# Will this change to a Trainium2 kernel pass its check?

The kernel runs 3 model parts in a row (loftr, citri, dsdec) on the 8 cores of one Trainium2 chip. It is written with Tile and Bass and kept as a source tree under src/, which a build step joins into one file. The check builds it, runs it in the instruction-level simulator with the race detector on, and compares the outputs with a reference. The source before the change passes.

## The change

~~~diff
--- a/src/citri/pair.py
+++ b/src/citri/pair.py
@@ -1,9 +1,9 @@
 from src.common import exchange
 from src.common.sections import solo
 HALF = 16
-def norm(k):
-    with solo(k, "pair", k.a.h3[:], k.a.h3p[:]):
-        exchange.to_partner(k, ((k.mark.h3, 1),), k.a.h3p[:], k.a.h3[:], k.pair.h3, k.pair.credit)
+def norm(k, more, *tensors):
+    with solo(k, "pair", k.a.h3[:], k.a.h3p[:], *tensors):
+        exchange.to_partner(k, ((k.mark.h3, 1),), k.a.h3p[:], k.a.h3[:], k.pair.h3, k.pair.credit, more)
         k.nc.gpsimd.nop().then_inc(k.mark.pair, 1)
     k.tc.no_sync_barrier()
 def parts(k, n):
--- a/src/common/exchange.py
+++ b/src/common/exchange.py
@@ -9,7 +9,7 @@
             cc.wait_inc(recv, inc, acquire=[dst])
         return cc.last_trigger
 GATHER = dict(repeat="R p f -> S p R f")
-def to_partner(k, ready, dst, src, there, credit=None):
+def to_partner(k, ready, dst, src, there, credit=None, more=None):
     pool = k.nc.gpsimd
     for arm in pool.switch_core_id(n=CHIP_ARMS):
         other = target(arm, arm.logical % 8 ^ 1)
@@ -19,4 +19,6 @@
         pool.remote_dma(dst, src, remote_sem=there, local_sem=k.sent.pair, **other)
         if credit:
             pool.remote_sem_update(remote_sem=credit, local_sem=k.sent.pair, **other)
+        if more:
+            more(arm)
 
--- a/src/common/kernel.py
+++ b/src/common/kernel.py
@@ -7,7 +7,7 @@
 RING = 8
 SMALL = "gains taps citri dsdec edge x0 x1 loftr keys values issued latent bdown"
 SECTIONS = "state dense pair gate attend project mlp final"
-MARKS = "state gate kvs qs mixs os hid3 pair y0 rows0 y0r y1r h3 parts rows1 y1 out0 out1 out2 out3"
+MARKS = "state gate kvs qs mixs os hid3 pair y0 y0r y1r h3 parts rows1 y1 out0 out1 out2 out3"
 ROWS = "y0 y1 fs"
 class Kernel:
     def __init__(self, tc, ins, outs):
--- a/src/common/rows.py
+++ b/src/common/rows.py
@@ -3,18 +3,19 @@
 def keep(k, places, own):
     for dst, src in places[0]:
         k.nc.sync.dma_start(out=dst, in_=src).then_inc(own, 16)
+def arm_sends(k, arm, places, far, sent, ready=()):
+    pool, rank = k.nc.gpsimd, arm.logical % 8
+    if rank:
+        for sem, value in ready:
+            pool.wait_ge(sem, value)
+        for dst, src in places[rank]:
+            pool.remote_dma(dst, src, remote_sem=far, local_sem=sent, **target(arm, 0))
+        pool.nop().then_inc(far, arrivals(len(places[rank])))
 def send(k, places, far, sent, ready=(), ends=()):
-    pool = k.nc.gpsimd
-    for arm in pool.switch_core_id(n=CHIP_ARMS):
-        rank = arm.logical % 8
-        if rank:
-            for sem, value in ready:
-                pool.wait_ge(sem, value)
-            for dst, src in places[rank]:
-                pool.remote_dma(dst, src, remote_sem=far, local_sem=sent, **target(arm, 0))
-            pool.nop().then_inc(far, arrivals(len(places[rank])))
-            for sem, count in ends:
-                pool.wait_ge(sem, engines(arm) * count)
+    for arm in k.nc.gpsimd.switch_core_id(n=CHIP_ARMS):
+        arm_sends(k, arm, places, far, sent, ready)
+        for sem, count in ends if arm.logical % 8 else ():
+            k.nc.gpsimd.wait_ge(sem, engines(arm) * count)
 def landed(k, every, far, count, own, mark):
     sp = k.nc.sync
     sp.clobber_nop([sp.lower_ap(every[:, :])])
--- a/src/schedule.py
+++ b/src/schedule.py
@@ -44,7 +44,7 @@
     return wait, lambda n: cache.copied(k, n, b, (bank,), before[0], alone=True)
 def second(k, n):
     a = k.a
-    with section(k, "dense", "0123", plan1.DENSE + plan2.DENSE, ("h3", 1, "h3 wuk", "4567"), ("y0r", 3, "y0r")):
+    with section(k, "dense", "0123", plan1.DENSE + plan2.DENSE, ("h3", 1, "wuk", "4567"), ("y0r", 3, "y0r h3")):
         stream.behind(k, 1)
         n = vectors.columns(k, n)
         n = mlp.bias(k, n)
@@ -79,7 +79,7 @@
     k.tc.no_sync_barrier()
     return n, [u.act - 3 + b for b in range(4)]
 def half(k, n, free):
-    with section(k, "pair", "0123", plan2.PAIR, ("gate", 3, "e2s hid2 wup wgate", "4567")):
+    with section(k, "pair", "0123", plan2.PAIR, ("gate", 3, "e2s hid2 wup wgate psend", "4567")):
         stream.behind(k, 2)
         load3.latent(k)
         n = vectors.pad(k, n, k.a.wgate)
@@ -97,7 +97,7 @@
     return n
 def third(k, n):
     a = k.a
-    with section(k, "gate", "01234567", plan3.GATE, ("kvs", 1, "kvs"), ("qs", 2, "qs"), ("y1r", 1, "y1r")):
+    with section(k, "gate", "01234567", plan3.GATE, ("kvs", 1, "kvs"), ("qs", 2, "qs y1r")):
         stream.behind(k, 3)
         stream.run(k, plan3.WUV, load3.third(k))
         n = down.own(k, n, range(6))
@@ -150,11 +150,7 @@
     state.gather(k)
     stream.release(k)
     n, free = second(k, n)
-    with solo(k, "rows0", k.y0[:, :], a.y0r[:]):
-        rows.send(k, out.places(k, k.y0), k.far.y0, k.sent.y0)
-        k.nc.gpsimd.nop().then_inc(k.mark.rows0, 1)
-    k.tc.no_sync_barrier()
-    pair.norm(k)
+    pair.norm(k, lambda arm: rows.arm_sends(k, arm, out.places(k, k.y0), k.far.y0, k.sent.y0), k.y0[:, :], a.y0r[:])
     stream.release(k)
     n = half(k, n, free)
     gate.gather(k)
@@ -165,7 +161,7 @@
     (n,) = got
     stream.release(k)
     with solo(k, "rows1", k.y1[:, :], a.y1r[:]):
-        rows.send(k, out2.places(k, k.y1), k.far.y1, k.sent.y1)
+        rows.send(k, out2.places(k, k.y1), k.far.y1, k.sent.y1, ((k.mark.y1r, 1),))
         k.nc.gpsimd.nop().then_inc(k.mark.rows1, 1)
     k.tc.no_sync_barrier()
     with solo(k, "y0", k.y0[:, :], a.y0r[:]):
~~~

## Review

The change moves the y0 send into the pair block, drops mark rows0, and alters which marks cover h3, y0r and y1r. Which lines of src/ name rows0, y0r, y1r, h3, h3p or psend, and so show the readers and writers concerned?

~~~text
$ grep -rnE 'rows0|y0r|y1r|h3|psend' src
src/citri/down.py:46:        nc.scalar.activation(out=a.psend[:, o, :], in_=out, func=AF.Identity, bias=a.vc2[:, at:at + 1]).then_inc(k.act, 1)
src/citri/norm.py:23:    return norms.scale(k, n, a.c2, a.rs3[:], a.h3, 128, a.vc2, [VEC["g_a"] + b for b in ORDER])
src/citri/norm.py:27:    k.nc.vector.tensor_copy(k.a.h3[:, :, 128].rearrange("p (q h) -> p q h", h=2), bias).then_inc(k.dve, 1)
src/citri/plan.py:6:    "ident brow pat y0o gb2 h3p psend vc2 wdown wsq ysb wuk wukT wkv lat5 latT5 "
src/citri/up.py:9:    x, j, width = (a.h3, 0, 129) if own else (a.h3p, 1, 128)
src/citri/up.py:11:        nc.tensor.wait_ge(k.pair.h3, HALF)
src/citri/out.py:8:    nc.scalar.copy(a.y1r[:], a.bf(6)).then_inc(mark, 1)
src/citri/out.py:11:    return [[(every[96 + 116 * r:212 + 116 * r, :], k.a.y1r[0:116, :]), (every[12 * r:12 * r + 12, :], k.a.y1r[116:128, :])] for r in range(8)]
src/citri/pair.py:5:    with solo(k, "pair", k.a.h3[:], k.a.h3p[:]):
src/citri/pair.py:6:        exchange.to_partner(k, ((k.mark.h3, 1),), k.a.h3p[:], k.a.h3[:], k.pair.h3, k.pair.credit)
src/citri/pair.py:10:    with solo(k, "parts", k.a.psend[:], k.a.precv[:]):
src/citri/pair.py:11:        exchange.to_partner(k, ((k.pair.credit, HALF), (k.act, n.act)), k.a.precv[:], k.a.psend[:], k.pair.parts)
src/schedule.py:47:    with section(k, "dense", "0123", plan1.DENSE + plan2.DENSE, ("h3", 1, "h3 wuk", "4567"), ("y0r", 3, "y0r")):
src/schedule.py:70:        n = conv.run(k, n, ready, lambda n: out.copy(k, out.turn(k, n), n.pe + 1, k.mark.y0r))
src/schedule.py:75:        k.nc.vector.nop().then_inc(k.mark.h3, 1)
src/schedule.py:100:    with section(k, "gate", "01234567", plan3.GATE, ("kvs", 1, "kvs"), ("qs", 2, "qs"), ("y1r", 1, "y1r")):
src/schedule.py:114:        n = out2.turn(k, n, g.dve, k.mark.y1r)
src/schedule.py:153:    with solo(k, "rows0", k.y0[:, :], a.y0r[:]):
src/schedule.py:155:        k.nc.gpsimd.nop().then_inc(k.mark.rows0, 1)
src/schedule.py:167:    with solo(k, "rows1", k.y1[:, :], a.y1r[:]):
src/schedule.py:171:    with solo(k, "y0", k.y0[:, :], a.y0r[:]):
src/schedule.py:176:    with solo(k, "y1", k.y1[:, :], a.y1r[:]):
src/common/arena.py:27:KEEP = [("y0c", [128, 4, 182], BF), ("y0o", [128, 4, 128], BF), ("y0r", [128, 2, 512], BF)]
src/common/arena.py:30:    ("h3", [128, 8, 129], BF), ("gb2", [128, 8], F32), ("h3p", [128, 8, 129], BF),
src/common/arena.py:33:    ("y1T", [128, 8, 128], BF), ("y1r", [128, 1024], BF),
src/common/arena.py:42:PSEND = [("psend", [128, 8, 128], BF)]
src/common/arena.py:74:    put("psend", spots["c2"][0], PSEND, 2048)
src/common/kernel.py:10:MARKS = "state gate kvs qs mixs os hid3 pair y0 rows0 y0r y1r h3 parts rows1 y1 out0 out1 out2 out3"
src/common/kernel.py:23:        self.pair = sems("pair", "credit h3 parts", fresh=True)
src/loftr/out.py:13:        k.nc.vector.tensor_copy(k.a.y0r[row:row + m, min(i, 1), :], k.a.bf(bank)[:m, at:at + 512]).then_inc(mark, 1)
src/loftr/out.py:16:    return [[(every[96 + 116 * r:212 + 116 * r, :], k.a.y0r[0:116, 0, :]), (every[12 * r:12 * r + 12, :], k.a.y0r[32:44, 1, :]),
src/loftr/out.py:17:               (every[1024 + 32 * r:1056 + 32 * r, :], k.a.y0r[0:32, 1, :])] for r in range(8)]
~~~

The matches put the y0r copies in src/loftr/out.py line 13 and sections at lines 47 and 100 of src/schedule.py. In what order do the sections and marks stand in src/schedule.py, and which section lists y0r or h3?

~~~text
$ cat -n src/schedule.py | sed -n '1,80p'
1	from src.citri import conv, down, gate, pair, up
2	from src.citri import load as load2
3	from src.citri import norm as norm2
4	from src.citri import out as out2
5	from src.citri import plan as plan2
6	from src.common import consts, rows, stream
7	from src.common.kernel import START
8	from src.common.sections import close, section, solo
9	from src.dsdec import cache, context, final, latent, scores, vectors, weights
10	from src.dsdec import down as down3
11	from src.dsdec import load as load3
12	from src.dsdec import mlp as mlp3
13	from src.dsdec import oproj as oproj3
14	from src.dsdec import plan as plan3
15	from src.dsdec import query as query3
16	from src.loftr import kv, load, mlp, norm, oproj, out, query, state
17	from src.loftr import plan as plan1
18	def first(k):
19	    with section(k, "state", "01234567", plan1.STATE, ("state", 4, "ssend")):
20	        load.start(k)
21	        n = consts.fixed(k, START)
22	        k.nc.tensor.wait_ge(k.dve, 1)
23	        consts.warm(k, 3, 60)
24	        n, ready = norm.run(k, n)
25	        n = p = kv.project(k, n, ready)
26	        consts.warm(k, 5, 12)
27	        n = kv.counts(k, n)
28	        n = kv.activate(k, n, p.pe)
29	        n = kv.state(k, n, k.mark.state)
30	        n = query.project(k, n)
31	        n = cache.latents(k, n, 0, ((2, 3, 0), (6, 7, 0)))
32	        n = load2.taps(k, n)
33	        n = load2.columns(k, n)
34	        n = load.columns(k, n)
35	        n = consts.means(k, n)
36	        n = state.blank(k, n)
37	        close(k, n, "state")
38	    return n
39	def between(k, b, bank):
40	    before = []
41	    def wait(n):
42	        before.append(n.pe)
43	        return cache.turned(k, n, b, (bank,))
44	    return wait, lambda n: cache.copied(k, n, b, (bank,), before[0], alone=True)
45	def second(k, n):
46	    a = k.a
47	    with section(k, "dense", "0123", plan1.DENSE + plan2.DENSE, ("h3", 1, "h3 wuk", "4567"), ("y0r", 3, "y0r")):
48	        stream.behind(k, 1)
49	        n = vectors.columns(k, n)
50	        n = mlp.bias(k, n)
51	        n = norm2.bias(k, n)
52	        n = conv.diagonals(k, n, range(8))
53	        n = down.begin(k, n)
54	        stream.run(k, plan3.LAT[2], [load3.cache(k, 2)])
55	        stream.run(k, plan1.WO, load.weights(k, "w_o"))
56	        stream.run(k, plan3.LAT[3], [*(load3.cache(k, b) for b in range(3, 6)), load3.keys(k)])
57	        n = cache.latents(k, n, 2, ((1, 6, 0),))
58	        consts.warm(k, 5, 16)
59	        n = state.total(k, n)
60	        n = query.mix(k, n)
61	        n = o = oproj.run(k, n)
62	        n = mlp.norm(k, n, *between(k, 3, (3, 4, 0, 0)))
63	        n = mlp.up(k, n)
64	        n = vectors.turn(k, n)
65	        n = mlp.down(k, n)
66	        stream.run(k, plan1.WMUP, load.weights(k, "w_mup", "w_mdown"))
67	        stream.run(k, plan2.WUP, load2.second(k, o.pe))
68	        down.bias(k)
69	        n, ready = conv.edges(k, n)
70	        n = conv.run(k, n, ready, lambda n: out.copy(k, out.turn(k, n), n.pe + 1, k.mark.y0r))
71	        c = n.pe
72	        n = vectors.blank(k, n)
73	        n = norm2.run(k, n, c, *between(k, 4, (4, 5, 0, 0)))
74	        k.nc.vector.wait_ge(k.dve, n.dve)
75	        k.nc.vector.nop().then_inc(k.mark.h3, 1)
76	        n = u = up.run(k, n, True)
77	        stream.run(k, plan3.WQ, load3.second(k, c))
78	        close(k, n, "dense")
79	    k.tc.no_sync_barrier()
80	    return n, [u.act - 3 + b for b in range(4)]
~~~

The matches after line 80 of src/schedule.py include the gate section at line 100, the rows0 block at line 153, and the rows1, y0 and y1 blocks at lines 167 to 176. In what order do the gate section, the rows0 block and the pair block stand?

~~~text
$ cat -n src/schedule.py | sed -n '80,159p'
80	    return n, [u.act - 3 + b for b in range(4)]
81	def half(k, n, free):
82	    with section(k, "pair", "0123", plan2.PAIR, ("gate", 3, "e2s hid2 wup wgate", "4567")):
83	        stream.behind(k, 2)
84	        load3.latent(k)
85	        n = vectors.pad(k, n, k.a.wgate)
86	        n = cache.keys(k, n, 4)
87	        n = cache.latents(k, n, 5, ((6, 7, 0),))
88	        before = n.act
89	        n = up.run(k, n, False, free, down.rows(k, n, before))
90	        n = n._replace(pe=n.pe + 1)
91	        n = gate.sums(k, n, k.mark.gate)
92	        m, act = n, n.act
93	        n = down.partial(k, n, range(1), act)
94	        n = gate.squeeze(k, n, k.mark.gate)
95	        n = down.partial(k, n, range(1, 8), act)
96	        close(k, n, "pair")
97	    return n
98	def third(k, n):
99	    a = k.a
100	    with section(k, "gate", "01234567", plan3.GATE, ("kvs", 1, "kvs"), ("qs", 2, "qs"), ("y1r", 1, "y1r")):
101	        stream.behind(k, 3)
102	        stream.run(k, plan3.WUV, load3.third(k))
103	        n = down.own(k, n, range(6))
104	        n = gate.excite(k, n)
105	        n = w = down.own(k, n, range(6, 8))
106	        n = gate.forward(k, n)
107	        n = f = query3.norm(k, n)
108	        n = h = down.scaled(k, n, w.pe)
109	        n = query3.project(k, n, f, k.mark.kvs)
110	        n = query3.absorb(k, n, k.mark.qs)
111	        k.nc.tensor.wait_ge(k.mark.qs, 2)
112	        n = g = down.gated(k, n, h.act)
113	        n = cache.rotary(k, n, (1, 2, 3))
114	        n = out2.turn(k, n, g.dve, k.mark.y1r)
115	        close(k, n, "gate")
116	    return n
117	def fourth(k, n):
118	    with section(k, "attend", "0123456", plan3.ATTEND, ("mixs", 1, "mixs")):
119	        stream.behind(k, 4)
120	        stream.run(k, plan3.WO, load3.fourth(k))
121	        n = p = scores.pack(k, n)
122	        n = final.blank(k, n)
123	        n = vectors.pad(k, n, k.a.wupg)
124	        k.nc.tensor.wait_ge(k.act, p.act)
125	        k.nc.tensor.wait_ge(k.dve, p.dve)
126	        n = u = scores.past(k, n, 0, range(5))
127	        n = latent.norm(k, n)
128	        n = scores.past(k, n, 1, range(2))
129	        n = m = weights.maximum(k, n._replace(dve=n.dve), 0, u.pe)
130	        n = r = latent.rotary(k, n, m.dve - 3)
131	        n = e = weights.powers(k, n, 0, m.dve)
132	        n = scores.new(k, n, r.dve)
133	        n = v = scores.past(k, n, 1, range(2, 5))
134	        n = q = weights.late(k, n, 0, n.dve)
135	        n = x = weights.maximum(k, n, 1, v.pe)
136	        n = f = weights.factors(k, n, 0, q.act)
137	        n = weights.powers(k, n, 1, x.dve)
138	        n = z = weights.late(k, n, 1, x.dve)
139	        n = weights.turn(k, n, 0, f.dve)
140	        n = g = weights.factors(k, n, 1, z.act)
141	        n = weights.turn(k, n, 1, g.dve)
142	        n = context.context(k, n)
143	        n = context.mix(k, n, k.mark.mixs)
144	        consts.warm(k, 3, 24)
145	        close(k, n, "attend")
146	    return n
147	def run(k):
148	    a = k.a
149	    n = first(k)
150	    state.gather(k)
151	    stream.release(k)
152	    n, free = second(k, n)
153	    with solo(k, "rows0", k.y0[:, :], a.y0r[:]):
154	        rows.send(k, out.places(k, k.y0), k.far.y0, k.sent.y0)
155	        k.nc.gpsimd.nop().then_inc(k.mark.rows0, 1)
156	    k.tc.no_sync_barrier()
157	    pair.norm(k)
158	    stream.release(k)
159	    n = half(k, n, free)
~~~

The dense section marks y0r three times and h3 once, before up.run and the section's close; the pair block replaces two blocks after it; y1r's mark comes after qs's. What does a section's tuple of mark, count, names and banks do, and how does solo order its tensors?

~~~text
$ cat -n src/common/sections.py | sed -n '1,80p'
1	CLOSERS = 4
2	def section(k, name, banks, names, *ready):
3	    done = {(getattr(k.fin, name), CLOSERS): k.a.pick(names, banks)} | {(getattr(k.mark, m), value): k.a.pick(*what) for m, value, *what in ready}
4	    return k.tc.tile_critical(name=name, done=done)
5	def solo(k, mark, *tensors):
6	    return k.tc.tile_critical(name=mark, done={(getattr(k.mark, mark), 1): list(tensors)})
7	def close(k, n, name):
8	    for engine, sem, count in ((k.nc.tensor, k.pe, n.pe), (k.nc.scalar, k.act, n.act), (k.nc.vector, k.dve, n.dve), (k.nc.gpsimd, k.pool, n.pool)):
9	        engine.wait_ge(sem, count)
10	        engine.nop().then_inc(getattr(k.fin, name), 1)
~~~

Lines 153 to 157 of src/schedule.py show the rows0 block followed by the pair block in the old code. What blocks follow from line 159 on, and which use k.far.y0, k.mark.y0 and rows1?

~~~text
$ cat -n src/schedule.py | sed -n '157,215p'
157	    pair.norm(k)
158	    stream.release(k)
159	    n = half(k, n, free)
160	    gate.gather(k)
161	    stream.release(k)
162	    pair.parts(k, n)
163	    got = []
164	    query3.scatter(k, lambda: got.append(third(k, n)))
165	    (n,) = got
166	    stream.release(k)
167	    with solo(k, "rows1", k.y1[:, :], a.y1r[:]):
168	        rows.send(k, out2.places(k, k.y1), k.far.y1, k.sent.y1)
169	        k.nc.gpsimd.nop().then_inc(k.mark.rows1, 1)
170	    k.tc.no_sync_barrier()
171	    with solo(k, "y0", k.y0[:, :], a.y0r[:]):
172	        rows.keep(k, out.places(k, k.y0), k.own.y0)
173	        rows.landed(k, k.y0, k.far.y0, 3, (k.own.y0, 48), k.mark.y0)
174	    rows.store(k, k.y0[:, :], k.outs[0][:, :])
175	    n = fourth(k, n)
176	    with solo(k, "y1", k.y1[:, :], a.y1r[:]):
177	        rows.keep(k, out2.places(k, k.y1), k.own.y1)
178	        rows.landed(k, k.y1, k.far.y1, 2, (k.own.y1, 32), k.mark.y1)
179	    sent = oproj3.gather_mix(k)
180	    rows.store(k, k.y1[0:512, :], k.outs[1][0:512, :], sent)
181	    with section(k, "project", "34", plan3.PROJECT, ("os", 1, "os")):
182	        n = oproj3.oproj(k, n, k.mark.os)
183	        consts.warm(k, 3, 32)
184	        close(k, n, "project")
185	    oproj3.gather_o(k)
186	    stream.release(k)
187	    with section(k, "mlp", "2356", plan3.MLP, ("hid3", 1, "hid3")):
188	        stream.behind(k, 5)
189	        stream.run(k, plan3.WDOWN, load3.sixth(k))
190	        n = mlp3.norm(k, n)
191	        n = mlp3.gate(k, n, k.mark.hid3)
192	        consts.warm(k, 6, 24)
193	        close(k, n, "mlp")
194	    sent = mlp3.gather_hidden(k)
195	    rows.store(k, k.y1[512:1024, :], k.outs[1][512:1024, :], sent)
196	    with section(k, "final", "01234", plan3.FINAL, *((f"out{q}", 1, f"y2r{q}") for q in range(4))):
197	        n = d = down3.down(k, n)
198	        final.send(k, d)
199	        k.nc.gpsimd.wait_ge(k.sent.pair, 48)
200	        consts.warm(k, 1, 30)
201	        n = final.total(k, n)
202	        close(k, n, "final")
203	    for q in range(4):
204	        (k.nc.sync if q % 2 else k.nc.scalar).dma_start(out=k.outs[2][:, q * 512:q * 512 + 512], in_=k.a.y2r[q][:])
~~~

The diff adds a call of more(arm) at the end of to_partner's loop over arms. What does src/common/exchange.py wait for, send and increment in that loop?

~~~text
$ cat -n src/common/exchange.py | sed -n '1,40p'
1	from src.common.cores import CHIP_ARMS, engines, target
2	EVERY = [list(range(8))]
3	def broadcast(tc, *moves, before=None):
4	    with tc.collective(replica_groups=EVERY, shared_outs=[dst for dst, _, _ in moves], sems=len(moves)) as cc:
5	        if before:
6	            before()
7	        incs = [cc.remote_dma_broadcast_einops(dst, src, remote_sem=recv, **pattern) for (dst, src, pattern), recv in zip(moves, cc.sems)]
8	        for (dst, _, _), recv, inc in zip(moves, cc.sems, incs):
9	            cc.wait_inc(recv, inc, acquire=[dst])
10	        return cc.last_trigger
11	GATHER = dict(repeat="R p f -> S p R f")
12	def to_partner(k, ready, dst, src, there, credit=None):
13	    pool = k.nc.gpsimd
14	    for arm in pool.switch_core_id(n=CHIP_ARMS):
15	        other = target(arm, arm.logical % 8 ^ 1)
16	        assert engines(arm, arm.logical % 8 ^ 1) == 16
17	        for sem, value in ready:
18	            pool.wait_ge(sem, value)
19	        pool.remote_dma(dst, src, remote_sem=there, local_sem=k.sent.pair, **other)
20	        if credit:
21	            pool.remote_sem_update(remote_sem=credit, local_sem=k.sent.pair, **other)
~~~

The arena places psend at the spot of c2. What are the full lists of DENSE and PAIR in src/citri/plan.py, and do they contain h3, y0r or y1r?

~~~text
$ cat -n src/citri/plan.py | sed -n '1,20p'
1	WUP, WDOWN, WSQ, WEX = 11, 13, 14, 15
2	DENSE = (
3	    "ones10 vc2 diag wup wdown wsq wex vr3 vc3 csb cs turn ub mu2 c2 c2q rs3 gb2 hid2 pat wq3 rot lat2 lat3 lat4 lat5 latT2 qs qpad whose "
4	)
5	PAIR = (
6	    "ident brow pat y0o gb2 h3p psend vc2 wdown wsq ysb wuk wukT wkv lat5 latT5 "
7	)
~~~

The blocks hand a dictionary named done to tile_critical, whose meaning decides what an entry waits for. PAIR in src/citri/plan.py keeps psend while the changed gate tuple adds it, so psend stands in two sets. Which pages in docs/ state what done= requires and does in a tile_critical?

~~~text
$ grep -rnE 'done=|done =|tile_critical' docs
(library or docs, not printed)
~~~

The grep in docs/ pointed to docs/trainium-docs/programming-models/02-tile.md lines 118 to 160 for done=, where a tile listed under several keys is finished at all of them. What does a later section wait for?

~~~text
$ cat -n docs/trainium-docs/programming-models/02-tile.md | sed -n '116,166p'
(library or docs, not printed)
~~~

Line 153 of that page showed that, where a section has done=, code after it that depends on what the body did with a listed tile is held by Tile until the value given for the tile is reached, so y1r counts as finished at mark qs 2. In the source, keep for y1 stands behind the loads of fourth, and on rank 0 nothing read so far waits for y1r. Which loads and credits does fourth have in src/dsdec/load.py?

~~~text
$ grep -rnE 'def |credits|k\.(pe|act|dve|pool|mark|fin)|return|a\.w|sync' src/dsdec/load.py
1:def cache(k, b):
2:    return k.a.lat[b][:], k.ins["dsdec_lat_past"][b].rearrange("(p j) c -> p j c", p=128), ()
3:def columns_of(k, tile, name):
4:    return tile[:, :, 0:352], k.ins["dsdec_w_" + name].rearrange("(b p) c -> p b c", p=128), ()
5:def values(k, b):
6:    return k.a.wuv[b][:], k.ins["dsdec_w_uv"].rearrange("(b p) h e -> p b (h e)", p=128)[:, b], ()
7:def keys(k):
8:    return k.a.wuk[:], k.ins["dsdec_w_uk"].rearrange("(b p) h e -> p b h e", p=128), ()
9:def second(k, conv):
10:    return [(k.a.wq3[:], k.ins["dsdec_w_q"].rearrange("(b p) c -> p b c", p=128), ((k.pe, conv),)),
12:def latent(k):
13:    k.nc.sync.dma_start(out=k.a.wkv[:], in_=k.ins["dsdec_w_kv"].rearrange("(b p) c -> p b c", p=128)).then_inc(k.small.latent, 16)
14:def third(k):
15:    return [*(values(k, b) for b in range(4)), columns_of(k, k.a.wgate, "gate")]
16:def fourth(k):
17:    return [(k.a.wo3[:], k.ins["dsdec_w_o"].rearrange("(b p) c -> p b c", p=128), ()), columns_of(k, k.a.wupg, "up")]
18:def sixth(k):
20:    t = k.a.wdown3[:].rearrange("p (r o) c -> p r o c", o=3)
21:    return [*((t[:, :, o, :], w[128 * o:128 * o + 128], ()) for o in range(2)), (t[0:96, :, 2, :], w[256:352], ())]
~~~

fourth in src/dsdec/load.py loads wo3 and wupg on sync with no credits. Line 8 of src/citri/out.py increments y1r's mark and not k.act, so close of the gate section need not cover it. Which pages in docs/ describe the race detector and the completion order of instructions on one engine?

~~~text
$ grep -rnE '[Rr]ace detect|in order.*(finish|complet)|same engine.*(finish|complet|wait|race)|(nop|increment).*(before|earlier) .*(finish|complet|writ)' docs
(library or docs, not printed)
~~~

The docs grep pointed to docs/trainium-docs/memories/02-psum.md. Does that page count a nop behind a copy as proof of completion?

~~~text
$ cat -n docs/trainium-docs/memories/02-psum.md | sed -n '203,217p'
(library or docs, not printed)
~~~

The page on PSUM said that a trailing nop does not prove completion. The remaining question is whether the detector reports rank 0's keep reading y1r beside the Act copy.

## Verdict

1. The change puts the y0 send into pair, finishes h3 at y0r 3, adds psend to gate 3, and finishes y1r at qs 2 with an explicit wait in rows1.
2. h3: closed. exchange.py lines 17-18 wait, ahead of the send at line 19, for mark.h3, which schedule.py lines 74-75 raise after k.dve. y0r: Tile waits for y0r 3 before the arms. k.y0 is listed in pair.
3. psend: closed. plan.py line 6 keeps it in PAIR, a tile under two keys is finished at both, and pair.py line 11 waits for k.act.
4. Semaphore counts: far.y0 gets the same sends and arrivals; rows0's mark had no other user than its own block.
5. y1r: Act copies it at out.py line 8, after schedule.py line 111 has seen qs 2. Before, Tile made rows1 and y1 wait for y1r 1. Now arm_sends waits only if rank is not 0; on rank 0 the Pool raises rows1 without it.
6. On rank 0 keep (rows.py lines 3-5, schedule.py line 177) reads y1r on sync after qs 2. The wo3 and wupg loads, ahead of it in the source, have no credits. close raises fin.gate by a nop after k.act, which the copy does not increment; the PSUM page says such a nop proves no completion.
7. This weighs most: nothing read orders copy and keep on rank 0, likely a data race. Left open: any hidden FIFO cover in the simulator.

Forecast: data race.

## The check

~~~text
tile_stack_loftr_citri_dsdec.py: 49 modules, 1634 lines
E   concourse.bass_interp.WorkerRaceCondition: Worker process crashed during simulation: 1 (exit code 1)
E   Worker 1 raised bass_rust.RaceCondition: Single-core race (core 0)
E   READ(timed_kernel/y1r_193) without proper synchronization with prior op WRITE(timed_kernel/y1r_193) which is Activation instruction #109, but this READ is only synchronized with Activation instructions through #108. The current op is SDMA packets on HWDGE queue of SP (qSPDynamicHW) engines 0,1,2,3 (#57 on engine 0).
E   Prior Instruction I-3554 : ACT TensorCopy wait:S[at_pe]>=93 out=[dt.bfloat16@timed_kernel/y1r_193_set:[[1024, 128], [1, 1024]]] in=[dt.bfloat16@bank6_set:[[1024, 128], [1, 1024]]]  update:S[mark_y1r]++1 layer=timed_kernel
E   Current Instruction I-4520 :  SP DMACopy wait:S[mark_qs]>=2 out=[dt.bfloat16@y1_every_set+98304:[[1024, 116], [1, 1024]]] in=[dt.bfloat16@timed_kernel/y1r_193_set:[[1024, 116], [1, 1024]]] queue=qSPDynamicHW mode=Copy oob_is_err=True cce_op=AluOpType.bypass single_packet=False ant_dge_precooked=True  update:S[own_y1]+=16 layer=timed_kernel
E   Prior WRITE AP: PhysicalAccessPattern(ap=[[1024, 128], [1, 1024]], offset=0, dtype=dt.bfloat16, dynamic_ap_info=None, memref='timed_kernel/y1r_193', memsetref='timed_kernel/y1r_193_set', shape_register=None, bass_ap=None)
E   Current READ AP: PhysicalAccessPattern(ap=[[1024, 116], [1, 1024]], offset=0, dtype=dt.bfloat16, dynamic_ap_info=None, memref='timed_kernel/y1r_193', memsetref='timed_kernel/y1r_193_set', shape_register=None, bass_ap=None)
E   Shadow view of prior WRITE:1470
E   Shadow view of current READ:1704
E   Prior Instruction Traceback:
E     File "test_sim_stack_loftr_citri_dsdec.py", line 1161, in test_tile_stack_loftr_citri_dsdec
E       _rtest()
E     File "test_sim_stack_loftr_citri_dsdec.py", line 867, in test_tile_stack_loftr_citri_dsdec
E       _ret = tile_stack_loftr_citri_dsdec_kernel(tc, ins, outs)
E     File "src/main.py:9, in tile_stack_loftr_citri_dsdec_kernel
E       schedule__run(common_kernel__Kernel(tc, ins, outs))
E     File "src/schedule.py:160, in schedule__run
E       dsdec_query__scatter(k, lambda: got.append(schedule__third(k, n)))
E     File "src/dsdec/query.py:61, in dsdec_query__scatter
E       common_exchange__broadcast(k.tc, (k.a.kvall[:], k.a.kvs[:], dict(rearrange="R (S b) c -> S b R c")),
E     File "src/common/exchange.py:6, in common_exchange__broadcast
E       before()
E     File "src/schedule.py:160, in <lambda>
E       dsdec_query__scatter(k, lambda: got.append(schedule__third(k, n)))
E     File "src/schedule.py:114, in schedule__third
E       n = citri_out__turn(k, n, g.dve, k.mark.y1r)
E     File "src/citri/out.py:8, in citri_out__turn
E       nc.scalar.copy(a.y1r[:], a.bf(6)).then_inc(mark, 1)
E   Current Instruction Traceback:
E     File "test_sim_stack_loftr_citri_dsdec.py", line 1161, in test_tile_stack_loftr_citri_dsdec
E       _rtest()
E     File "test_sim_stack_loftr_citri_dsdec.py", line 867, in test_tile_stack_loftr_citri_dsdec
E       _ret = tile_stack_loftr_citri_dsdec_kernel(tc, ins, outs)
E     File "src/main.py:9, in tile_stack_loftr_citri_dsdec_kernel
E       schedule__run(common_kernel__Kernel(tc, ins, outs))
E     File "src/schedule.py:173, in schedule__run
E       common_rows__keep(k, citri_out__places(k, k.y1), k.own.y1)
E     File "src/common/rows.py:5, in common_rows__keep
E       k.nc.sync.dma_start(out=dst, in_=src).then_inc(own, 16)
E   caused by RuntimeError: in instruction I-4520: OpDebugInfo(OpDebugInfoData { op_name: None, tensorizer_id: None, filename: Some("tile_stack_loftr_citri_dsdec.py"), lineno: Some(622), bass_funcname: Some("common_rows__keep"), kernel_name: Some("test_tile_stack_loftr_citri_dsdec:timed_kernel"), 
1 failed
~~~

## Finding the cause

The detector names the case weighed: SP's keep reads y1r with qs 2 as its wait, beside Act's copy that raises mark_y1r, on core 0. Which lines of the changed src/ name y1r or call keep, so that each reader's wait can be settled?

~~~text
$ grep -rnE 'y1r|rows\.keep|arm_sends' src
src/citri/out.py:8:    nc.scalar.copy(a.y1r[:], a.bf(6)).then_inc(mark, 1)
src/citri/out.py:11:    return [[(every[96 + 116 * r:212 + 116 * r, :], k.a.y1r[0:116, :]), (every[12 * r:12 * r + 12, :], k.a.y1r[116:128, :])] for r in range(8)]
src/schedule.py:100:    with section(k, "gate", "01234567", plan3.GATE, ("kvs", 1, "kvs"), ("qs", 2, "qs y1r")):
src/schedule.py:114:        n = out2.turn(k, n, g.dve, k.mark.y1r)
src/schedule.py:153:    pair.norm(k, lambda arm: rows.arm_sends(k, arm, out.places(k, k.y0), k.far.y0, k.sent.y0), k.y0[:, :], a.y0r[:])
src/schedule.py:163:    with solo(k, "rows1", k.y1[:, :], a.y1r[:]):
src/schedule.py:164:        rows.send(k, out2.places(k, k.y1), k.far.y1, k.sent.y1, ((k.mark.y1r, 1),))
src/schedule.py:168:        rows.keep(k, out.places(k, k.y0), k.own.y0)
src/schedule.py:172:    with solo(k, "y1", k.y1[:, :], a.y1r[:]):
src/schedule.py:173:        rows.keep(k, out2.places(k, k.y1), k.own.y1)
src/common/arena.py:33:    ("y1T", [128, 8, 128], BF), ("y1r", [128, 1024], BF),
src/common/rows.py:6:def arm_sends(k, arm, places, far, sent, ready=()):
src/common/rows.py:16:        arm_sends(k, arm, places, far, sent, ready)
src/common/kernel.py:10:MARKS = "state gate kvs qs mixs os hid3 pair y0 y0r y1r h3 parts rows1 y1 out0 out1 out2 out3"
~~~

The grep shows y1r's two uses behind the gate section: the rows1 sends, which wait for mark y1r on ranks other than 0, and keep at line 173 of src/schedule.py, which has no such wait. Does a wait on sync ahead of keep order that read on core 0?

The detector names Act's copy into y1r, I-3554 from src/citri/out.py line 8, which raises mark_y1r, and the SP DMA I-4520 from rows.keep at src/schedule.py line 173, which shows a wait for mark_qs 2. The changed line 100 lists y1r under qs 2, but line 111 already waits for qs 2 before out2.turn at line 114 issues the copy, so that value does not show the copy as finished. The wait that replaces the listed mark, at line 164, stands in arm_sends under "if rank": on core 0 the Pool never executes it, and keep on sync has no wait for y1r of its own. The read is thus synchronized with Act through instruction 108, while the copy is instruction 109.

~~~diff
--- a/src/schedule.py
+++ b/src/schedule.py
@@ -170,6 +170,7 @@
     rows.store(k, k.y0[:, :], k.outs[0][:, :])
     n = fourth(k, n)
     with solo(k, "y1", k.y1[:, :], a.y1r[:]):
+        k.nc.sync.wait_ge(k.mark.y1r, 1)
         rows.keep(k, out2.places(k, k.y1), k.own.y1)
         rows.landed(k, k.y1, k.far.y1, 2, (k.own.y1, 32), k.mark.y1)
     sent = oproj3.gather_mix(k)
~~~

The check likely passes. Sync waits for the increment attached to Act's copy before it issues keep, on every rank, so the read of y1r on core 0 is ordered. The sends of rows1 keep their own wait. The copy does not depend on the y1 block, so a deadlock is unlikely.

~~~text
tile_stack_loftr_citri_dsdec.py: 49 modules, 1635 lines
Relative error of output 0 in the simulator: 2.717e-03
Relative error of output 1 in the simulator: 4.004e-03
Relative error of output 2 in the simulator: 4.575e-03
1 passed
~~~

## Why

In src/schedule.py the change lists y1r under mark qs at 2 in the gate section. PE's wait for qs 2 at line 111 stands ahead of out2.turn, which issues Act's copy into y1r (src/citri/out.py line 8), so that value does not show the copy finished. The added wait for mark y1r stands under "if rank" in arm_sends, so rank 0 skips it. There, rows.keep's SP DMA, printed with a wait for qs 2, read y1r, and the detector raised RaceCondition on core 0. With a sync wait for mark y1r ahead of keep as the sole further edit, the check passed. In these runs, keep's read raced where y1r was listed under qs and rank 0 skipped the added wait; it held with y1r listed under its copy's own mark, or with sync waiting for that mark.

Read before the verdict: src/schedule.py:1-80, src/schedule.py:80-159, src/common/sections.py:1-80, src/schedule.py:157-215, src/common/exchange.py:1-40, src/citri/plan.py:1-20, docs/trainium-docs/programming-models/02-tile.md:116-166, docs/trainium-docs/memories/02-psum.md:203-217.
